# Will this change to a Trainium2 kernel pass its check?

The kernel runs 3 model parts in a row (cnx2, whispe, mpt1b) on the 8 cores of one Trainium2 chip. It is written with Tile and Bass and kept as a source tree under src/, which a build step joins into one file. The check builds it, runs it in the instruction-level simulator with the race detector on, and compares the outputs with a reference. The source before the change passes.

## The change

~~~diff
--- a/src/mpt1b/fold.py
+++ b/src/mpt1b/fold.py
@@ -1,16 +1,18 @@
 from src.common.consts import ALU
-def fold(g, s, n, alone=False, tiles=range(8)):
+def scale(g, s, n, tiles=range(8)):
+    t, L, nc = g.t, g.lanes, g.nc
+    w, cols = t[f"w{n}3"], t["cols3"]
+    marks = {k: L.act.mark(nc.scalar.mul(w[:, k, :], w[:, k, :], cols[:, k:k + 1])) for k in tiles}
+    s.done(marks[tiles[-1]], w, cols)
+    return marks
+def add(g, s, n, marks, tiles):
     t, L, nc = g.t, g.lanes, g.nc
     w, cols = t[f"w{n}3"], t["cols3"]
     for k in tiles:
-        if alone:
-            first = L.dve.mark(nc.vector.tensor_scalar_mul(w[:, k, :], w[:, k, :], cols[:, k:k + 1]))
-        else:
-            first = L.act.mark(nc.scalar.mul(w[:, k, :], w[:, k, :], cols[:, k:k + 1]))
-        L.dve.wait(first)
+        L.dve.wait(marks[k])
         m = L.dve.mark(nc.vector.scalar_tensor_tensor(w[:, k, :], w[:, 8 + k, :], cols[:, 8 + k:9 + k], w[:, k, :], ALU.mult, ALU.add))
     s.done(m, w, cols)
-    if not alone:
-        s.done(first, w, cols)
     return m
+def fold(g, s, n):
+    return add(g, s, n, scale(g, s, n), range(8))
 
--- a/src/schedule.py
+++ b/src/schedule.py
@@ -11,7 +11,7 @@
 from src.common.warm import act_table, warm
 from src.mpt1b import load as load3, mix as mix3, out as out3, qkv as qkv3
 from src.mpt1b.cache import flip
-from src.mpt1b.fold import fold as fold3
+from src.mpt1b import fold as fold3
 from src.mpt1b.scores import scores
 from src.whispe import config as config2, load as load2, mlp, mlp_first
 from src.whispe.attend import Attention
@@ -87,7 +87,7 @@
         down1.down(g, s, 3, only=1, ring="down1 rest")
         for c in range(1, 4):
             flip(g, s, c)
-        fold3(g, s, "q")
+        fold3.fold(g, s, "q")
     st.issue("load.o2", g.wo2, sent=[t["hs2b"]])
     a = g.attention = Attention(g)
     with L.section("whispe.first") as s:
@@ -167,12 +167,13 @@
     with L.section("whispe.owned") as s:
         for c in (4, 5):
             flip(g, s, c, ring="late")
-        fold3(g, s, "k", tiles=range(4))
+        m_k = g.m_k = fold3.scale(g, s, "k")
+        fold3.add(g, s, "k", m_k, range(4))
         mlp_first.owned(g, s, b[0])
     mlp_first.send_owned(g)
     with L.section("whispe.normB") as s:
         m = oproj(g, s, False, b[4])
-        m, _ = pair_norm(g, s, "_B", b[4][:], t["zB"], b[4], [m], keep=t["x2B"])
+        m, _ = pair_norm(g, s, "_B", b[4][:], t["zB"], b[4], [m], keep=t["x2B"], meanwhile=lambda: fold3.add(g, s, "k", m_k, (4, 5)))
         flip(g, s, 6, ring="late", dve_too=False)
         to_mlp = t["zB"], pair_blocks, (b[5], b[6]), [((t["hsBa"], t["hsBb"]), t["cols2"], config2.COL_GM, config2.COL_BM)], ([m], [m])
         to_channels(g, s, *to_mlp, chunks=(0,))
@@ -181,24 +182,22 @@
     for c in "ab":
         g.ex.gather(t["hm" + c][:], t["hsB" + c][:], "R p k c -> S p R k c")
     with L.section("mpt1b.gap") as s:
-        fold3(g, s, "k", tiles=range(4, 8))
         flip(g, s, 7, ring="late", dve_too=False)
         merge(g, s, True, b[0])
-        warm(g, s, 2, b[4], t["wdn2"])
+        warm(g, s, 4, b[4], t["wdn2"])
     st.issue("load.V", load3.out_weights(g) + g.V, sent=[t["hsBa"]])
 def next_token(g):
     t, b, L = g.t, g.banks, g.lanes
     with L.section("mpt1b.queries") as s:
         m = mlp_first.total(g, s)
-        m, _ = pair_norm(g, s, "_3", t["y1A"][:], t["z3"], t["y1A"], [m])
+        m, _ = pair_norm(g, s, "_3", t["y1A"][:], t["z3"], t["y1A"], [m], meanwhile=lambda: fold3.add(g, s, "k", g.m_k, (6, 7)))
         m = qkv3.channels(g, s, b[1:3], [m])
         qkv3.queries(g, s, b[0], m)
     for n in ("y0", "y0B"):
         g.root.collect(n, t[n], 8)
-    with L.section("mpt1b.scores") as s:
-        m_v = fold3(g, s, "v")
+    with L.section("whispe.up") as s:
+        m_v = fold3.fold(g, s, "v")
         mlp.up(g, s, (b[4], b[5], b[7], b[3]))
-        m = scores(g, s, b[1], b[2])
     for c in range(3):
         with L.section(f"whispe.down{c}") as s:
             mlp.down(g, s, c)
@@ -206,6 +205,12 @@
     g.stream.issue("gate.y0", [], sent=[t["yp22"]])
     for n in ("y0", "y0B"):
         g.root.store(n, g.outs[0])
+    with L.section("mpt1b.scores") as s:
+        m = scores(g, s, b[1], b[2])
+    for c in range(2):
+        with L.section(f"whispe.total{c}") as s:
+            mlp.total(g, s, c, b[4])
+        g.root.gather(f"y1{c}", t[f"y1{c}"])
     g.ex.known(*(t[f"V{c}"] for c in range(8)))
     with L.section("mpt1b.mix") as s:
         m = mix3.weights(g, s, b[0], b[2], (*m, qkv3.values(g, s, b[1], m_v)))
@@ -213,10 +218,6 @@
     mix3.send(g)
 def end(g):
     t, b, L = g.t, g.banks, g.lanes
-    for c in range(2):
-        with L.section(f"whispe.total{c}") as s:
-            mlp.total(g, s, c, b[4])
-        g.root.gather(f"y1{c}", t[f"y1{c}"])
     with L.section("mpt1b.project") as s:
         out3.project(g, s, b[0])
     out3.send(g)
~~~

## Review

The diff moves the fold of k into three sections, moves scores after down and totals before mix. This read of src/schedule.py is to find out what stands at the changed lines from 160 to the end, with sends and collects.

~~~text
$ cat -n src/schedule.py | sed -n '160,235p'
160	        a.keep(s, 6)
161	        a.keep(s, 7)
162	    a.send()
163	    down1.send(g, 3)
164	def own_rows(g):
165	    t, b, st, L = g.t, g.banks, g.stream, g.lanes
166	    st.issue("load.wv", g.w3[2:], sent=[t["mixT"]])
167	    with L.section("whispe.owned") as s:
168	        for c in (4, 5):
169	            flip(g, s, c, ring="late")
170	        fold3(g, s, "k", tiles=range(4))
171	        mlp_first.owned(g, s, b[0])
172	    mlp_first.send_owned(g)
173	    with L.section("whispe.normB") as s:
174	        m = oproj(g, s, False, b[4])
175	        m, _ = pair_norm(g, s, "_B", b[4][:], t["zB"], b[4], [m], keep=t["x2B"])
176	        flip(g, s, 6, ring="late", dve_too=False)
177	        to_mlp = t["zB"], pair_blocks, (b[5], b[6]), [((t["hsBa"], t["hsBb"]), t["cols2"], config2.COL_GM, config2.COL_BM)], ([m], [m])
178	        to_channels(g, s, *to_mlp, chunks=(0,))
179	    with L.section("whispe.normB2") as s:
180	        to_channels(g, s, *to_mlp, chunks=(1,))
181	    for c in "ab":
182	        g.ex.gather(t["hm" + c][:], t["hsB" + c][:], "R p k c -> S p R k c")
183	    with L.section("mpt1b.gap") as s:
184	        fold3(g, s, "k", tiles=range(4, 8))
185	        flip(g, s, 7, ring="late", dve_too=False)
186	        merge(g, s, True, b[0])
187	        warm(g, s, 2, b[4], t["wdn2"])
188	    st.issue("load.V", load3.out_weights(g) + g.V, sent=[t["hsBa"]])
189	def next_token(g):
190	    t, b, L = g.t, g.banks, g.lanes
191	    with L.section("mpt1b.queries") as s:
192	        m = mlp_first.total(g, s)
193	        m, _ = pair_norm(g, s, "_3", t["y1A"][:], t["z3"], t["y1A"], [m])
194	        m = qkv3.channels(g, s, b[1:3], [m])
195	        qkv3.queries(g, s, b[0], m)
196	    for n in ("y0", "y0B"):
197	        g.root.collect(n, t[n], 8)
198	    with L.section("mpt1b.scores") as s:
199	        m_v = fold3(g, s, "v")
200	        mlp.up(g, s, (b[4], b[5], b[7], b[3]))
201	        m = scores(g, s, b[1], b[2])
202	    for c in range(3):
203	        with L.section(f"whispe.down{c}") as s:
204	            mlp.down(g, s, c)
205	        mlp.send(g, c)
206	    g.stream.issue("gate.y0", [], sent=[t["yp22"]])
207	    for n in ("y0", "y0B"):
208	        g.root.store(n, g.outs[0])
209	    g.ex.known(*(t[f"V{c}"] for c in range(8)))
210	    with L.section("mpt1b.mix") as s:
211	        m = mix3.weights(g, s, b[0], b[2], (*m, qkv3.values(g, s, b[1], m_v)))
212	        mix3.cache(g, s, b[6], m, lambda: out3.residual(g, s, (b[5], b[7])))
213	    mix3.send(g)
214	def end(g):
215	    t, b, L = g.t, g.banks, g.lanes
216	    for c in range(2):
217	        with L.section(f"whispe.total{c}") as s:
218	            mlp.total(g, s, c, b[4])
219	        g.root.gather(f"y1{c}", t[f"y1{c}"])
220	    with L.section("mpt1b.project") as s:
221	        out3.project(g, s, b[0])
222	    out3.send(g)
223	    g.stream.known(*(t[n] for n in ("wv3", *(f"V{c}" for c in range(8)), "wo3", "rsA", "hma", "hmb", "yr13", "yr20", "yr21", "yr22", "rmix3")))
224	    for c in range(2):
225	        g.root.store_gathered(f"y1{c}", g.outs[1])
226	    with L.section("mpt1b.finish") as s:
227	        out3.finish(g, s)
228	    out3.store(g)
~~~

The lines gave the old order: scores inside the section of line 198, totals in end after mix3.send on line 213. This look is to find out which files make up src/, so that the owners of memory, order and queues can be opened.

~~~text
$ wc -l src/*
    1 src/NAME
  206 src/build.py
    8 src/cnx2/config.py
   49 src/cnx2/conv.py
   14 src/cnx2/down.py
    7 src/cnx2/fold.py
   44 src/cnx2/grn.py
   22 src/cnx2/load.py
   16 src/cnx2/merge.py
   29 src/cnx2/norm.py
   20 src/cnx2/plan.py
   25 src/cnx2/up.py
   34 src/common/arena.py
   50 src/common/consts.py
   23 src/common/exchange.py
   35 src/common/norm.py
   59 src/common/order.py
   22 src/common/partials.py
   42 src/common/root.py
   11 src/common/softmax.py
   30 src/common/stream.py
   41 src/common/transpose.py
    9 src/common/warm.py
   37 src/main.py
   19 src/mpt1b/cache.py
    5 src/mpt1b/config.py
   15 src/mpt1b/fold.py
   20 src/mpt1b/load.py
   46 src/mpt1b/mix.py
   33 src/mpt1b/out.py
   18 src/mpt1b/plan.py
   51 src/mpt1b/qkv.py
   31 src/mpt1b/scores.py
  228 src/schedule.py
   83 src/whispe/attend.py
   11 src/whispe/config.py
   23 src/whispe/load.py
   46 src/whispe/mlp.py
   49 src/whispe/mlp_first.py
   13 src/whispe/oproj.py
   27 src/whispe/plan.py
   30 src/whispe/qkv.py
 1582 total
~~~

The listing names src/common/order.py. This read is to find out what mark, wait, done and section do, since the moved sections rely on them.

~~~text
$ cat -n src/common/order.py | sed -n '1,59p'
1	from contextlib import contextmanager
2	class Lane:
3	    def __init__(self, tc, engine, name):
4	        self.engine, self.sem, self.n, self.base = engine, tc.alloc_semaphore(name), 0, 0
5	    def mark(self, inst):
6	        inst.then_inc(self.sem, 1)
7	        self.n += 1
8	        return self, self.n
9	    def wait(self, *marks):
10	        need = {}
11	        for lane, n in marks:
12	            need[lane] = max(n, need.get(lane, 0))
13	        for lane, n in need.items():
14	            if n > lane.base:
15	                self.engine.wait_ge(lane.sem, n - lane.base)
16	class Ring:
17	    def __init__(self, *slots):
18	        self.slots, self.credits, self.n = slots, [()] * len(slots), 0
19	    def take(self, lane):
20	        at = self.n % len(self.slots)
21	        self.n += 1
22	        lane.wait(*self.credits[at])
23	        return at, self.slots[at]
24	    def give(self, at, *marks):
25	        self.credits[at] = marks
26	class Section:
27	    def __init__(self, settled):
28	        self.table, self.tail, self.settled, self.read = {}, [], settled, {}
29	    def done(self, mark, *tensors):
30	        lane, n = mark
31	        self.read.update({id(t): t for t in tensors if id(t) in self.settled})
32	        tensors = [t for t in tensors if id(t) not in self.settled]
33	        if tensors:
34	            self.table.setdefault((lane.sem, n - lane.base), []).extend(t[:] for t in tensors)
35	    def last(self, lane, *tensors):
36	        self.tail.append((lane, tensors))
37	class Lanes:
38	    def __init__(self, tc):
39	        nc = tc.nc
40	        self.tc = tc
41	        self.pe, self.act, self.dve, self.pool = (
42	            Lane(tc, e, n) for e, n in ((nc.tensor, "pe"), (nc.scalar, "act"), (nc.vector, "dve"), (nc.gpsimd, "pool")))
43	        self.all = (self.pe, self.act, self.dve, self.pool)
44	        self.settled = set()
45	    def settle(self, *tensors):
46	        self.settled |= {id(t) for t in tensors}
47	    @contextmanager
48	    def section(self, name):
49	        s = Section(self.settled)
50	        with self.tc.tile_critical(name=name, done=s.table):
51	            yield s
52	            for lane, tensors in s.tail:
53	                s.done((lane, lane.n), *tensors)
54	            used = [lane for lane in self.all if lane.n > lane.base]
55	            for lane in used:
56	                s.table.setdefault((lane.sem, lane.n - lane.base), [])
57	            s.table.setdefault((used[0].sem, 1), []).extend(t[:] for t in s.read.values())
58	        for lane in self.all:
59	            lane.base = lane.n
~~~

No line read so far shows the memory map of whispe. This read of src/whispe/mlp.py is to find out which banks, rings and tiles up, down and total use.

~~~text
$ cat -n src/whispe/mlp.py | sed -n '1,46p'
1	from src.common.consts import ACT, ALU
2	from src.common.partials import add_terms, tile_sums
3	from src.common.warm import act_table
4	from src.whispe.config import CHUNKS, COL_UP, ROW_DOWN, tile_of
5	def up_term(g, m, kk, bank):
6	    t = g.t
7	    return g.nc.tensor.matmul(bank[:], t["wup2"][:, tile_of(kk), 128 * m:128 * m + 128], t["hm" + "ab"[kk // 4]][:, :, kk % 4, :], start=(kk == 0), stop=(kk == 7))
8	def up(g, s, banks):
9	    for m, bank in enumerate(banks):
10	        for kk in range(4):
11	            up_term(g, m, kk, bank)
12	    for m, bank in enumerate(banks):
13	        for kk in range(4, 8):
14	            mm = up_term(g, m, kk, bank)
15	        gelu(g, s, m, bank, g.lanes.pe.mark(mm))
16	    act_table(g, ACT.Exp)
17	def gelu(g, s, m, bank, mm):
18	    t, L, nc = g.t, g.lanes, g.nc
19	    s.done(mm, t["wup2"], t["hma"], t["hmb"], bank)
20	    L.act.wait(mm)
21	    out, src = t["hid2"][:, m, :].rearrange("p (m r i) -> p r m i", r=8, i=16), bank[:].rearrange("p (r m i) -> p r m i", r=8, i=16)
22	    m_a = L.act.mark(nc.scalar.activation(out, src, ACT.Gelu_apprx_tanh, bias=t["cols2"][:, COL_UP + m:COL_UP + m + 1]))
23	    s.done(m_a, t["hid2"], t["cols2"], bank)
24	def down(g, s, c, *after):
25	    t = g.t
26	    g.lanes.pe.wait(*after)
27	    for n, tile in enumerate(CHUNKS[c]):
28	        m = tile_sums(g, s, lambda k: t["hid2"][:, k, tile * 128:(tile + 1) * 128], t["wdn2"], g.rings["down2"], (t[f"yp2{c}"], n))
29	    s.done(m, t["hid2"], t["wdn2"])
30	def send(g, c):
31	    t = g.t
32	    g.ex.scatter(t[f"yr2{c}"][:], t[f"yp2{c}"][:], "R (S i) t c -> S (R i) t c", sizes={"i": 16})
33	def total(g, s, half, bank):
34	    t, L, nc = g.t, g.lanes, g.nc
35	    rows = slice(32 * half, 32 * half + 32)
36	    places = [slice(64 * h + 32 * half, 64 * h + 32 * half + 32) for h in range(2)]
37	    bias = (lambda h: t["pick"][:, ROW_DOWN, :32], lambda h, cols: t["brows"][:, cols])
38	    if half == 0:
39	        add_terms(g, s, bank, [slice(64 * h + 32, 64 * h + 64) for h in range(2)], [bias], [t["pick"], t["brows"]])
40	    terms, arrived = [bias], []
41	    for c in ((0,), (1, 2))[half]:
42	        arrived.append(t[f"yr2{c}"])
43	        for n, tile in enumerate(CHUNKS[c]):
44	            terms.append((lambda h, k=tile: t["sel"][:, k, rows], lambda h, cols, a=arrived[-1], n=n: a[:, n, cols]))
45	    L.dve.wait(add_terms(g, s, bank, places, terms, [t["pick"], t["brows"], t["sel"], *arrived]))
46	    s.done(L.dve.mark(nc.vector.tensor_tensor(t[f"y1{half}"][:], bank[:], t["x2B"][:], ALU.add)), t[f"y1{half}"], t["x2B"], bank)
~~~

The moved call scores(g, s, b[1], b[2]) stands on line 201 of src/schedule.py. This read of src/mpt1b/scores.py is to find out which tiles, banks and marks it uses and hands on.

~~~text
$ cat -n src/mpt1b/scores.py | sed -n '1,31p'
1	from src.common import softmax
2	from src.common.consts import ALU
3	from src.mpt1b.config import PAST, PER, SCALE
4	def scores(g, s, b_s, b_t):
5	    t, L, nc = g.t, g.lanes, g.nc
6	    pe, act, dve, pool = L.all
7	    S, T, P, D, mx, sm = (t[n] for n in ("S3", "T3", "P3", "D3", "mxT", "smT"))
8	    caches = [t[f"KT{c}"] for c in range(8)]
9	    for h in range(2):
10	        for b in range(64):
11	            c = h * 64 + b
12	            m = nc.tensor.matmul(b_s[:, c:c + 1], caches[b // PER][:, b % PER, h, :, :].rearrange("p q s -> p (q s)"), t["qT3"][:, c:c + 1], start=True, stop=True)
13	    dve.wait(pe.mark(m))
14	    for h in range(2):
15	        c = slice(h * 64, h * 64 + 64)
16	        m = dve.mark(nc.vector.tensor_scalar(S[:, c], b_s[:, c], SCALE, t["bias3"][:, h:h + 1], ALU.mult, ALU.add))
17	    s.done(m, S, b_s, t["bias3"])
18	    nc.tensor.matmul(b_t[:, PAST:PAST + 1], t["prod3"][:], t["ones32"][:, 0:1], start=True, stop=True)
19	    pe.wait(m)
20	    m = pe.mark(nc.tensor.transpose(b_t[:, :PAST], S[:], t["ident32"][:]))
21	    s.done(m, *caches, t["qT3"], t["prod3"], t["ones32"], t["ident32"], S, b_s, b_t)
22	    m = softmax.largest(g, mx, b_t[:, :PAST + 1], m)
23	    s.done(m, mx, b_t)
24	    m = softmax.exponentials(g, T, b_t[:, :PAST + 1], mx, sm, m)
25	    s.done(m, T, mx, sm, b_t)
26	    softmax.inverse(g, sm, m)
27	    m_w = dve.mark(nc.vector.tensor_scalar_mul(P[:], T[:, :PAST], sm[:, 0:1]))
28	    m_d = dve.mark(nc.vector.tensor_scalar(D[:], t["ident"][:], T[:, PAST:PAST + 1], sm[:, 0:1], ALU.mult, ALU.mult))
29	    s.done(m_w, P)
30	    s.done(m_d, D, T, sm, t["ident"])
31	    return m_w, m_d
~~~

The meanwhile callbacks enter pair_norm. This read of src/common/norm.py is to find out at which point meanwhile runs, and what pair_norm does with its return value.

~~~text
$ cat -n src/common/norm.py | sed -n '1,35p'
1	from src.common.consts import ALU
2	EPS = 1e-5
3	def stats_plan(names, region, at):
4	    plan = {}
5	    for n in names:
6	        plan["st" + n], plan["mv" + n], plan["rs" + n] = (region, at, [128, 2, 6]), (region, at + 64, [128, 2]), (region, at + 96, [128, 1])
7	        at += 128
8	    return plan
9	def inverse_root(g, s, rs, var, after):
10	    L, nc = g.lanes, g.nc
11	    L.pool.wait(after)
12	    m = L.pool.mark(nc.gpsimd.tensor_tensor(rs[:], var, g.t["power"][:rs.shape[0], 0:1], ALU.pow))
13	    s.last(L.pool, rs, g.t["power"])
14	    return m
15	def pair_norm(g, s, key, src, z, src_tensor, after=(), keep=None, meanwhile=None):
16	    t, L, nc = g.t, g.lanes, g.nc
17	    act, dve = L.act, L.dve
18	    st, mv, rs = (t[n + key] for n in ("st", "mv", "rs"))
19	    dve.wait(*after)
20	    m = dve.mark(nc.vector.bn_stats(st[:, 0, :], src))
21	    dve.wait(m)
22	    nc.vector.tensor_tensor(st[0:64, 1, :], st[64:128, 0, :], t["eps"][64:128, :], ALU.add)
23	    dve.wait(dve.mark(nc.vector.tensor_tensor(st[64:128, 1, :], st[0:64, 0, :], t["eps"][0:64, :], ALU.add)))
24	    m_k = ()
25	    if keep is not None:
26	        act.wait(m)
27	        m_k = (act.mark(nc.scalar.copy(keep[:], src)),)
28	        s.done(m_k[0], keep, src_tensor)
29	    m_r = inverse_root(g, s, rs, mv[:, 1:2], dve.mark(nc.vector.bn_aggr(mv[:], st[:])))
30	    if meanwhile:
31	        meanwhile()
32	    dve.wait(m_r, *m_k)
33	    m = dve.mark(nc.vector.tensor_scalar(z[:], src if keep is None else keep[:], mv[:, 0:1], rs[:, 0:1], ALU.subtract, ALU.mult))
34	    s.done(m, st, mv, rs, z, src_tensor, t["eps"], *([keep] if m_k else []))
35	    return m, m_k
~~~

The totals move ahead of the mix. This read of src/common/root.py is to find out on which queue gather, collect, store and store_gathered run and on which semaphores they count.

~~~text
$ cat -n src/common/root.py | sed -n '1,42p'
1	from concourse import mybir
2	from concourse.replica_groups import get_cc_xor_peer_info
3	from src.common.consts import BF
4	PARTS = {"y0": (0, 4, (0, 64)), "y0B": (512, 2, (0, 32)), "y10": (0, 2, (0, 64)), "y11": (256, 2, (32, 96))}
5	PLAN = {"land_y10": ("kt", 0, [128, 2, 1024], BF), "land_y11": ("kt", 4096, [128, 2, 1024], BF)}
6	ARRIVALS = tuple(PLAN)
7	def few(mask, n):
8	    bits = [1 << b for b in range(16) if mask >> b & 1][:n]
9	    assert len(bits) == n, (mask, n)
10	    return sum(bits)
11	class Root:
12	    def __init__(self, g):
13	        self.g = g
14	        self.bufs = {n: g.nc.dram_tensor(f"root_{n}", [128 * PARTS[n][1], 1024], BF) for n in ("y0", "y0B")}
15	    def arrivals(self):
16	        return [b[:, :] for b in self.bufs.values()]
17	    def collect(self, name, src, engines):
18	        cc, sem, buf, (_, tiles, starts) = self.g.ex.cc, self.g.ex.slot(), self.bufs[name], PARTS[name]
19	        places = buf[:, :].rearrange("(t r i) (h c) -> r h t i c", r=8, i=16, h=2)
20	        for arm in self.g.tc.SwitchCoreId([mybir.EngineType.Pool], n=128):
21	            rank = arm.logical % 8
22	            to = get_cc_xor_peer_info(arm.logical, rank, node_id_4=arm.node_id_4)
23	            for h in range(2):
24	                cc.remote_dma(places[rank, h], src[starts[h]:starts[h] + 16 * tiles, :], remote_sem=sem, pid=to.peer_pid, routing_id=to.peer_routing_id, dma_engine_mask=few(to.peer_dma_mask, engines))
25	            if rank == 0:
26	                cc.wait_inc(sem, 16 * engines, acquire=[buf[:, :]])
27	    def store(self, name, out):
28	        first, tiles, _ = PARTS[name]
29	        for _ in self.only():
30	            self.g.nc.sync.dma_start(out=out[first:first + 128 * tiles, :], in_=self.bufs[name][:, :])
31	    def gather(self, name, src):
32	        land, (_, tiles, starts) = self.g.t[f"land_{name}"], PARTS[name]
33	        for h in range(2):
34	            self.g.ex.gather(land[:, :, 512 * h:512 * h + 512], src[starts[h]:starts[h] + 16 * tiles, :], "R (t i) c -> S (R i) t c", sizes={"t": tiles}, final=True)
35	    def only(self):
36	        for arm in self.g.tc.SwitchCoreId([mybir.EngineType.SP], n=128):
37	            if arm.logical % 8 == 0:
38	                yield
39	    def store_gathered(self, name, out):
40	        first, tiles, _ = PARTS[name]
41	        for _ in self.only():
42	            self.g.nc.sync.dma_start(out=out[first:first + 128 * tiles, :].rearrange("(t p) c -> p t c", p=128), in_=self.g.t[f"land_{name}"][:])
~~~

The tiles of mpt1b are unread so far. This read of src/mpt1b/plan.py is to find out where wk3, q, score and mix tiles lie, and who shares those bytes.

~~~text
$ cat -n src/mpt1b/plan.py | sed -n '1,18p'
1	from src.common.consts import BF, F32
2	from src.mpt1b.config import CHUNKS, PER
3	PLAN = {
4	    **{f"K{c}": ("ks", 4096 * c, [128, PER, 2, 128], BF) for c in range(CHUNKS)},
5	    **{f"V{c}": ("ks", 4096 * c, [128, PER, 2, 128], BF) for c in range(CHUNKS)},
6	    **{f"KT{c}": ("kt", 4096 * c, [128, PER, 2, 2, 64], BF) for c in range(CHUNKS)},
7	    "wq3": ("wa", 0, [128, 16, 256], BF), "wk3": ("wa", 8192, [128, 16, 256], BF), "wv3": ("d", 0, [128, 16, 256], BF),
8	    "wo3": ("yr", 0, [128, 16, 256], BF),
9	    "rmix3": ("h1", 8192, [128, 8, 128], BF), "ry2": ("hd", 0, [128, 8, 128], BF),
10	    "z3": ("s1", 0, [128, 512], BF),
11	    "h3a": ("s1", 1024, [128, 4, 64], BF), "h3b": ("s1", 1536, [128, 4, 64], BF),
12	    "qT3": ("s1", 3072, [128, 128], BF), "prod3": ("s1", 3328, [128, 128], F32), "vT3": ("s1", 3840, [128, 128], F32),
13	    "S3": ("s1", 4352, [128, 128], F32), "T3": ("wb", 0, [128, 129], F32), "P3": ("wb", 544, [128, 128], BF),
14	    "D3": ("wb", 800, [128, 128], BF), "mix3": ("wb", 1056, [128, 128], BF), "pT3": ("s1", 11584, [128, 2, 64, 2], BF),
15	    "o3": ("wb", 1312, [128, 128], BF), "y1r": ("wb", 2048, [128, 4, 128], BF), "y2": ("s1", 8992, [128, 8, 128], BF),
16	    "rows3": ("const", 7424, [16, 128], BF), "mxT": ("s1", 11520, [128, 1], F32), "smT": ("s1", 11552, [128, 1], F32),
17	}
18	ARRIVALS = ("rmix3", "ry2")
~~~

Line 5 of root.py puts land_y10 and land_y11 at kt 0 and 4096, where line 6 of mpt1b/plan.py puts KT0 and KT1, and line 12 of scores.py reads them. This read of src/common/exchange.py is to find out whether a gather waits for the receiver to be done with the landing place.

~~~text
$ cat -n src/common/exchange.py | sed -n '1,23p'
1	GROUPS = [list(range(8))]
2	class Exchange:
3	    def __init__(self, cc, nc):
4	        self.cc, self.nc, self.next, self.last = cc, nc, 0, []
5	    def known(self, *loads):
6	        self.nc.gpsimd.keepalive_nop([self.nc.gpsimd.lower_ap(t[:]) for t in loads])
7	    def slot(self):
8	        self.next += 1
9	        return self.cc.sems[self.next - 1]
10	    def _send(self, dst, src, alone=False, final=False, **how):
11	        sem = self.slot()
12	        if final:
13	            self.last.append((self.slot(), src))
14	            how["local_sem"] = self.last[-1][0]
15	        inc = self.cc.remote_dma_broadcast_einops(dst, src, remote_sem=sem, **how)
16	        self.cc.wait_inc(sem, inc, acquire=[dst], block_collective=alone)
17	    def finish(self):
18	        for sem, src in self.last:
19	            self.cc.wait_inc(sem, self.nc.gpsimd.remote_dma_broadcast_local_sem_inc, acquire_for_writing=[src], block_collective=True)
20	    def gather(self, dst, src, pattern, sizes=None, alone=False, final=False, **how):
21	        self._send(dst, src, alone, final, repeat=pattern, sizes=sizes, **how)
22	    def scatter(self, dst, src, pattern, sizes=None, alone=False):
23	        self._send(dst, src, alone, rearrange=pattern, sizes=sizes)
~~~

Lines 10 to 19 of exchange.py show a send and a wait_inc on arrivals, and no wait for the receiver. Hazards now named: peers writing land_y10 over KT0 before the receiver's scores, bank 2 and bank 4 between down2 and the moved parts, done marks of wk3. This read of src/common/partials.py is to find out how the down2 ring and add_terms take banks and when the totals wait on them.

~~~text
$ cat -n src/common/partials.py | sed -n '1,22p'
1	def tile_sums(g, s, lhs, w, ring, out):
2	    L, nc = g.lanes, g.nc
3	    for h, (lane, copy) in enumerate(((L.dve, nc.vector.tensor_copy), (L.act, nc.scalar.copy))):
4	        cols = slice(512 * h, 512 * h + 512)
5	        at, bank = ring.take(L.pe)
6	        for m in range(4):
7	            mm = nc.tensor.matmul(bank[:], lhs(m), w[:, m, cols], start=(m == 0), stop=(m == 3))
8	        mm = L.pe.mark(mm)
9	        lane.wait(mm)
10	        m = lane.mark(copy(out[0][:, out[1], cols], bank[:]))
11	        ring.give(at, m)
12	        s.done(mm, bank)
13	        s.done(m, bank, out[0])
14	    return mm
15	def add_terms(g, s, bank, places, terms, tensors):
16	    L, nc = g.lanes, g.nc
17	    for n, (lhs, rhs) in enumerate(terms):
18	        for h, rows in enumerate(places):
19	            m = nc.tensor.matmul(bank[rows, :], lhs(h), rhs(h, slice(512 * h, 512 * h + 512)), start=(n == 0), stop=(n == len(terms) - 1))
20	    m = L.pe.mark(m)
21	    s.done(m, bank, *tensors)
22	    return m
~~~

The fold hazard is still open. This read of src/mpt1b/qkv.py is to find out which marks guard wk3 and wv3 in queries and values, and the banks they use.

~~~text
$ cat -n src/mpt1b/qkv.py | sed -n '1,51p'
1	from src.common.consts import ALU, BF
2	from src.common.transpose import pair_blocks
3	from src.mpt1b.config import SCALE
4	from src.whispe.config import tile_of
5	def slope_bias(g):
6	    t = g.t
7	    for q in range(2):
8	        g.nc.gpsimd.iota(t["dist3"][64 * q:64 * q + 64, :], pattern=[[0, 1]], base=q - 128, channel_multiplier=2, allow_small_or_imprecise_dtypes=True)
9	    g.nc.vector.tensor_scalar_mul(t["bias3"][:], t["slope3"][:], t["dist3"][:, 0:1])
10	    g.lanes.settle(t["bias3"])
11	def channels(g, s, banks, after):
12	    t, L, nc = g.t, g.lanes, g.nc
13	    marks = []
14	    L.pe.wait(*after)
15	    for c, (lane, copy) in enumerate(((L.dve, nc.vector.tensor_copy), (L.act, nc.scalar.copy))):
16	        ps, out = banks[c][:].bitcast(BF), t["h3" + "ab"[c]]
17	        for at, pieces in pair_blocks(c)[1]:
18	            off = pieces[0][0]
19	            m = nc.tensor.transpose(ps[:, off:off + 128], t["z3"][:, at:at + 128], t["ident"][:])
20	        lane.wait(L.pe.mark(m))
21	        marks.append(lane.mark(copy(out[:].rearrange("p k q -> p (k q)"), ps[:, :256])))
22	        s.done(marks[c], out, banks[c])
23	    s.last(L.pe, t["z3"], t["ident"], *banks)
24	    return marks
25	def project(g, out, n, h):
26	    for kk in range(8):
27	        src = g.t["h3" + "ab"[kk // 4]][:, kk % 4, :]
28	        m = g.nc.tensor.matmul(out, g.t[f"w{n}3"][:, tile_of(kk), 128 * h:128 * h + 128], src, start=(kk == 0), stop=(kk == 7))
29	    return m
30	def queries(g, s, bank, after):
31	    t, L, nc = g.t, g.lanes, g.nc
32	    L.pe.wait(*after)
33	    for i, n in enumerate("qk"):
34	        for h in range(2):
35	            m = project(g, bank[:, (2 * i + h) * 64:(2 * i + h) * 64 + 64], n, h)
36	    L.dve.wait(L.pe.mark(m))
37	    L.dve.wait(L.dve.mark(nc.vector.tensor_copy(t["qT3"][:], bank[:, 0:128])))
38	    m = L.dve.mark(nc.vector.scalar_tensor_tensor(t["prod3"][:], bank[:, 128:256], SCALE, t["qT3"][:], ALU.mult, ALU.mult))
39	    s.done(m, t["qT3"], t["prod3"], bank)
40	    s.last(L.pe, *(t[n] for n in ("wq3", "wk3", "h3a", "h3b")), bank)
41	def values(g, s, bank, after):
42	    t, L, nc = g.t, g.lanes, g.nc
43	    L.pe.wait(after)
44	    for h in range(2):
45	        m = project(g, bank[:, 64 * h:64 * h + 64], "v", h)
46	    m = L.pe.mark(m)
47	    s.done(m, t["wv3"], t["h3a"], t["h3b"], bank)
48	    L.act.wait(m)
49	    m = L.act.mark(nc.scalar.copy(t["vT3"][:], bank[:, 0:128]))
50	    s.done(m, t["vT3"], bank)
51	    return m
~~~

The weightiest hazard is a peer's y10 or y11 arriving over KT0 or KT1 while nothing orders the receiver's score matmuls before it. What does the check report on the changed kernel?

## Verdict

1. The change moves scores behind the three mlp.down sections and sends, moves both totals and root gathers ahead of mix, and splits the fold of wk3.
2. root.py line 5 puts land_y10 at kt 0 and land_y11 at kt 4096. mpt1b/plan.py line 6 puts KT0 and KT1 there. scores.py line 12 reads them on PE. root.py line 34 broadcasts from each core into the peers.
3. Before: a peer's total needs yr20, or yr21 and yr22 (mlp.py lines 41 and 42). Each receiver sent those partials after its scores matmuls, which stood ahead of down on PE. So a peer's gather followed the receiver's reads.
4. Now: partials leave before the scores. A peer's gather follows the peer's own scores, not the receiver's. exchange.py lines 15 and 16 send without a release.
5. Fold: scale's ACT marks cross sections; order.py line 14 drops such waits, and w is declared through done, so Tile likely orders them. In queries, the DVE add precedes z3 and PE waits for z3 (norm.py lines 30 to 33, qkv.py lines 14 and 32). The fold hazard is closed there.
6. Banks 1, 2 and 4 are declared through done; tile_critical was not read, so this stays open, likely safe.
7. Step 4 weighs most: likely a race.

Forecast: data race.

## The check

~~~text
tile_stack_cnx2_whispe_mpt1b.py: 40 modules, 1420 lines
E   concourse.bass_interp.WorkerRaceCondition: Worker process crashed during simulation: 1 (exit code 1), 2 (exit code 1), 3 (exit code 1), 4 (exit code 1), 5 (exit code 1), 6 (exit code 1), 7 (exit code 1), 8 (exit code 1)
E   Worker 1 raised bass_rust.RaceCondition: Multi-core race on timed_kernel/land_y10_278: prior op issued by core 0, current op issued by core 3 (detected on core 0)
E   WRITE(timed_kernel/land_y10_278) without proper synchronization with prior op READ(timed_kernel/KT0_246) which is core 0 PE instruction #911, but this WRITE is only synchronized with core 0 PE instructions through #894.
E   Prior Instruction I-3038 :  PE Matmult out=[dt.float32@bank1_set:[[512, 128], [1, 1]]] in=[dt.bfloat16@timed_kernel/qT3_263_set:[[128, 128], [1, 1]], dt.bfloat16@timed_kernel/KT0_246_set:[[2048, 128], [1, 128]]] start_tensor_calc=True stop_tensor_calc=True tile_size=(128, 128) tile_position=(0, 0)  layer=timed_kernel
E   Current Instruction I-3203 :  PL RemoteDMABroadcastHostgenTriggerAnt wait:S[pe]>=126 out=[dt.bfloat16@timed_kernel/land_y10_278_set:[[2048, 128], [1024, 2], [1, 512]]] in=[dt.bfloat16@timed_kernel/y10_208_set:[[512, 32], [1, 512]]] contiguous_bytes=1024 remote_sem=173 remote_sem_name=collective_27_88 local_sem_update=SyncUpdate(sync_type='semaphore', id=174, ant_name='collective_28_88', update_mode='sem-add-imm', update_value=16, update_reg=None) src_stride_d=0 src_stride_i=4194304 src_stride_j=262144 dst_stride_s=4194304 dst_stride_i=2048 dst_stride_j=262144 dim_i=2 dim_j=16 dst_shared=False cce=0 cce_dtype=0 replica_group_size=8 port_peer_only=False  layer=timed_kernel
E   Prior READ AP: PhysicalAccessPattern(ap=[[2048, 128], [1, 128]], offset=0, dtype=dt.bfloat16, dynamic_ap_info=None, memref='timed_kernel/KT0_246', memsetref='timed_kernel/KT0_246_set', shape_register=None, bass_ap=None)
E   Current WRITE AP: PhysicalAccessPattern(ap=[[2048, 16], [1024, 2], [1, 512]], offset=98304, dtype=dt.bfloat16, dynamic_ap_info=None, memref='timed_kernel/land_y10_278', memsetref='timed_kernel/land_y10_278_set', shape_register=None, bass_ap=None)
E   Shadow view of prior READ:1713
E   Shadow view of current WRITE:2357
E   Prior Instruction Traceback:
E     File "test_sim_stack_cnx2_whispe_mpt1b.py", line 1161, in test_tile_stack_cnx2_whispe_mpt1b
E       _rtest()
E     File "test_sim_stack_cnx2_whispe_mpt1b.py", line 867, in test_tile_stack_cnx2_whispe_mpt1b
E       _ret = tile_stack_cnx2_whispe_mpt1b_kernel(tc, ins, outs)
E     File "src/main.py:37, in tile_stack_cnx2_whispe_mpt1b_kernel
E       schedule__run(g)
E     File "src/schedule.py:28, in schedule__run
E       schedule__next_token(g)
E     File "src/schedule.py:209, in schedule__next_token
E       m = mpt1b_scores__scores(g, s, b[1], b[2])
E     File "src/mpt1b/scores.py:12, in mpt1b_scores__scores
E       m = nc.tensor.matmul(b_s[:, c:c + 1], caches[b // mpt1b_config__PER][:, b % mpt1b_config__PER, h, :, :].rearrange("p q s -> p (q s)"), t["qT3"][:, c:c + 1], start=True, stop=True)
E   Current Instruction Traceback:
E     File "test_sim_stack_cnx2_whispe_mpt1b.py", line 1161, in test_tile_stack_cnx2_whispe_mpt1b
E       _rtest()
E     File "test_sim_stack_cnx2_whispe_mpt1b.py", line 867, in test_tile_stack_cnx2_whispe_mpt1b
E       _ret = tile_stack_cnx2_whispe_mpt1b_kernel(tc, ins, outs)
E     File "src/main.py:37, in tile_stack_cnx2_whispe_mpt1b_kernel
E       schedule__run(g)
E     File "src/schedule.py:28, in schedule__run
E       schedule__next_token(g)
E     File "src/schedule.py:213, in schedule__next_token
E       g.root.gather(f"y1{c}", t[f"y1{c}"])
E     File "src/common/root.py:34, in gather
E       self.g.ex.gather(land[:, :, 512 * h:512 * h + 512], src[starts[h]:starts[h] + 16 * tiles, :], "R (t i) c -> S (R i) t c", sizes={"t": tiles}, final=True)
E     File "src/common/exchange.py:21, in gather
E       self._send(dst, src, alone, final, repeat=pattern, sizes=sizes, **how)
E     File "src/common/exchange.py:15, in _send
E       inc = self.cc.remote_dma_broadcast_einops(dst, src, remote_sem=sem, **how)
E     File "concourse/tile.py", line 989, in remote_dma_broadcast_einops
E     File "concourse/bass.py", line 830, in remote_dma_broadcast_einops
E   (The other workers' errors are in this exception's `raised`, and on stderr.)
1 failed
~~~

## Finding the cause

The output names core 3 writing land_y10 over KT0 on core 0, synchronised through PE instruction 894 while the score matmul is 911. Region wa at 0 holds wq3, which qkv.py line 35 reads in queries. This look is to find out the complete list of lines in src/ that name region wa or wq3.

~~~text
$ grep -rnE '"wa"|wq3|"wk3|w\{n\}3' src
src/mpt1b/plan.py:7:    "wq3": ("wa", 0, [128, 16, 256], BF), "wk3": ("wa", 8192, [128, 16, 256], BF), "wv3": ("d", 0, [128, 16, 256], BF),
src/mpt1b/fold.py:4:    w, cols = t[f"w{n}3"], t["cols3"]
src/mpt1b/fold.py:10:    w, cols = t[f"w{n}3"], t["cols3"]
src/mpt1b/load.py:13:    return [(t[f"w{n}3"], [(t[f"w{n}3"][:, k:k + 4, :], ins[f"mpt1b_w_{n}"][:, :].rearrange("(k p) n -> p k n", p=128)[:, k:k + 4, :]) for k in range(0, 16, 4)]) for n in "qkv"]
src/mpt1b/qkv.py:28:        m = g.nc.tensor.matmul(out, g.t[f"w{n}3"][:, tile_of(kk), 128 * h:128 * h + 128], src, start=(kk == 0), stop=(kk == 7))
src/mpt1b/qkv.py:40:    s.last(L.pe, *(t[n] for n in ("wq3", "wk3", "h3a", "h3b")), bank)
src/cnx2/plan.py:4:    "wup1a": ("wa", 0, [128, 4, 512], BF), "wup1b": ("wa", 4096, [128, 4, 512], BF), "wdn1": ("wa", 8192, [128, 4, 1024], BF),
src/schedule.py:106:    g.ex.known(*(t[n] for n in ("K3", "K4", "K5", "wqkv2", "wq3", "wo2a", "wo2b")))
src/common/arena.py:6:    ("wa", 16384),
~~~

The previous lines leave open whether the output part of mpt1b touches the landings or y1. This read of src/mpt1b/out.py is to find out what residual, project, finish and store read and write.

~~~text
$ cat -n src/mpt1b/out.py | sed -n '1,33p'
1	from src.common.consts import ALU
2	def residual(g, s, banks):
3	    t, L, nc = g.t, g.lanes, g.nc
4	    for h in range(2):
5	        m = L.pe.mark(nc.tensor.matmul(banks[h][:], t["selrow"][:, h, :], t["y1A"][:], start=True, stop=True))
6	        s.done(m, t["selrow"], t["y1A"], banks[h])
7	        L.act.wait(m)
8	        for q in range(2):
9	            qp, src = slice(64 * q, 64 * q + 64), banks[h][:].rearrange("p (r q c) -> p q r c", q=2, c=128)
10	            m = L.act.mark(nc.scalar.copy(t["y1r"][qp, 2 * h:2 * h + 2, :], src[qp, q]))
11	        s.done(m, t["y1r"], banks[h])
12	def project(g, s, bank):
13	    t, L, nc = g.t, g.lanes, g.nc
14	    for k in range(16):
15	        for q in range(2):
16	            m = nc.tensor.matmul(bank[64 * q:64 * q + 64, :128], t["rmix3"][:, k // 2, (k % 2) * 64:(k % 2) * 64 + 64], t["wo3"][:, k, 128 * q:128 * q + 128], start=(k == 0), stop=(k == 15))
17	    m = L.pe.mark(m)
18	    s.done(m, t["rmix3"], t["wo3"], bank)
19	    L.dve.wait(m)
20	    s.done(L.dve.mark(nc.vector.tensor_copy(t["o3"][:], bank[:, :128])), t["o3"], bank)
21	def send(g):
22	    g.ex.gather(g.t["ry2"][:], g.t["o3"][:], "R p c -> S p R c", final=True)
23	    g.ex.finish()
24	def finish(g, s):
25	    t, L, nc = g.t, g.lanes, g.nc
26	    for j in (0, 4):
27	        m = L.dve.mark(nc.vector.tensor_tensor(t["y2"][:, j:j + 4, :], t["ry2"][:, j:j + 4, :], t["y1r"][:], ALU.add))
28	    s.done(m, t["y2"], t["ry2"], t["y1r"])
29	def store(g):
30	    rows = g.outs[2][:, :].rearrange("s (r q c) -> q s r c", q=2, c=128)
31	    for _ in g.root.only():
32	        for q in range(2):
33	            g.nc.sync.dma_start(out=rows[q], in_=g.t["y2"][64 * q:64 * q + 64, :, :])
~~~

The message quoted comes from worker 1 and names KT0. This look at check.log is to find out which other tensors the workers named in race messages.

~~~text
$ grep -rnE 'without proper synchronization|Multi-core race on|SemaphoreRace' check.log
31:bass_rust.RaceCondition: Multi-core race on timed_kernel/land_y10_278: prior op issued by core 7, current op issued by core 3 (detected on core 7)
97:bass_rust.RaceCondition: Multi-core race on timed_kernel/land_y10_278: prior op issued by core 4, current op issued by core 3 (detected on core 4)
163:bass_rust.RaceCondition: Multi-core race on timed_kernel/land_y10_278: prior op issued by core 5, current op issued by core 3 (detected on core 5)
229:bass_rust.RaceCondition: Multi-core race on timed_kernel/land_y10_278: prior op issued by core 1, current op issued by core 3 (detected on core 1)
295:bass_rust.RaceCondition: Multi-core race on timed_kernel/land_y10_278: prior op issued by core 3, current op issued by core 4 (detected on core 3)
361:bass_rust.RaceCondition: Multi-core race on timed_kernel/land_y10_278: prior op issued by core 2, current op issued by core 3 (detected on core 2)
427:bass_rust.RaceCondition: Multi-core race on timed_kernel/land_y10_278: prior op issued by core 0, current op issued by core 3 (detected on core 0)
493:bass_rust.RaceCondition: Multi-core race on timed_kernel/land_y10_278: prior op issued by core 6, current op issued by core 3 (detected on core 6)
558:E   Worker 1 raised bass_rust.RaceCondition: Multi-core race on timed_kernel/land_y10_278: prior op issued by core 0, current op issued by core 3 (detected on core 0)
559:E   WRITE(timed_kernel/land_y10_278) without proper synchronization with prior op READ(timed_kernel/KT0_246) which is core 0 PE instruction #911, but this WRITE is only synchronized with core 0 PE instructions through #894.
~~~

The plans of layer 1 are unread so far. This read of src/cnx2/plan.py is to find out which tiles of the first layer lie in region wa.

~~~text
$ cat -n src/cnx2/plan.py | sed -n '1,20p'
1	from src.cnx2.config import CHUNKS, OWN, ROWS
2	from src.common.consts import BF, F32
3	PLAN = {
4	    "wup1a": ("wa", 0, [128, 4, 512], BF), "wup1b": ("wa", 4096, [128, 4, 512], BF), "wdn1": ("wa", 8192, [128, 4, 1024], BF),
5	    "xw": ("hd", 0, [124, 1024], BF), "hid1": ("hd", 2048, [128, 4, 768], BF),
6	    "diag": ("d", 0, [128, 56, 128], BF),
7	    **{f"{n}1{c}": (region, 2048 * tiles[0], [128, len(tiles), 1024], BF) for n, region in (("yp", "d"), ("yr", "yr")) for c, tiles in enumerate(CHUNKS)},
8	    **{f"h1{c}": ("h1", 128 * ROWS * c, [128, 8, 8, ROWS], BF) for c in range(OWN // ROWS)},
9	    "xT0": ("s1", 0, [128, 4, 102], BF), "xT1": ("s1", 832, [128, 4, 102], BF), "z1": ("s1", 1664, [96, 1024], BF),
10	    "hs1": ("s1", 3712, [128, OWN // ROWS, 8, ROWS], BF),
11	    "xr1": ("s1", 5248, [96, 1024], BF), "ls1": ("s1", 7296, [128, 1024], BF),
12	    "rows1": ("s1", 9344, [72, 128], BF), "move": ("s1", 9600, [128, 102], BF), "move32": ("s1", 11040, [128, 102], F32),
13	    "junk1": ("s1", 9856, [128, 8 * ROWS], BF),
14	    "st1": ("s1", 10624, [96, 2, 6], F32), "mv1": ("s1", 10688, [96, 2], F32), "rs1": ("s1", 10720, [96, 1], F32),
15	    "nm1": ("s1", 10752, [96, 1], F32), "sq1": ("s1", 10368, [128, 4 * OWN // ROWS], F32), "size1": ("s1", 10816, [128, 4], F32),
16	    "part1": ("s1", 10848, [128, 1], F32), "allp1": ("s1", 10880, [128, 1], F32), "mine1": ("s1", 12096, [1, 1], F32), "tot1": ("s1", 10912, [128, 4], F32),
17	    "inv1": ("s1", 10944, [128, 1], F32), "sc1": ("s1", 10976, [128, 4], F32), "gs1": ("s1", 11008, [128, 4], F32),
18	    "y0": ("s2", 0, [128, 512], BF), "y0B": ("s2", 1024, [64, 512], BF),
19	}
20	ARRIVALS = (*(f"h1{c}" for c in range(OWN // ROWS)), "allp1", "yr10", "yr11", "yr12", "yr13")
~~~

The lists show a race on land_y10 on all eight cores, with KT0 printed as the prior read for core 0; region wa holds wq3 at 0, and plan lines name only wup1a, wup1b, wdn1, wq3 and wk3 there. queries reads wq3 on PE in a section ahead of down. Does the kernel pass with both landings in the bytes of wq3?

The message names a write of land_y10 issued by core 3 and a read of KT0 by core 0 PE instruction 911, while the write is ordered with core 0 PE only through 894. root.py line 5 places land_y10 at kt 0 and land_y11 at kt 4096, the bytes of KT0 and KT1 in mpt1b/plan.py line 6. A peer's gather follows its total, which needs yr20 from each core. The change moved scores in schedule.py behind the three down sections, so a core sends its partials before its scores matmuls at scores.py line 12, and a peer may write over KT0 first. In region wa, wq3 is last read by queries, at qkv.py line 35, ahead of the down matmuls on PE, so the partials still prove that read done.

~~~diff
--- a/src/common/root.py
+++ b/src/common/root.py
@@ -2,7 +2,7 @@
 from concourse.replica_groups import get_cc_xor_peer_info
 from src.common.consts import BF
 PARTS = {"y0": (0, 4, (0, 64)), "y0B": (512, 2, (0, 32)), "y10": (0, 2, (0, 64)), "y11": (256, 2, (32, 96))}
-PLAN = {"land_y10": ("kt", 0, [128, 2, 1024], BF), "land_y11": ("kt", 4096, [128, 2, 1024], BF)}
+PLAN = {"land_y10": ("wa", 0, [128, 2, 1024], BF), "land_y11": ("wa", 4096, [128, 2, 1024], BF)}
 ARRIVALS = tuple(PLAN)
 def few(mask, n):
     bits = [1 << b for b in range(16) if mask >> b & 1][:n]
~~~

The check likely passes: the landings take 4096 bytes each at wa 0 and wa 4096, inside the 8192 bytes of wq3, whose PE reads stand before the down matmuls. The race on land_y10 likely disappears, and land_y11 likely shows none.

~~~text
tile_stack_cnx2_whispe_mpt1b.py: 40 modules, 1420 lines
Relative error of output 0 in the simulator: 2.859e-03
Relative error of output 1 in the simulator: 4.533e-03
Relative error of output 2 in the simulator: 5.919e-03
1 passed
~~~

## Why

The change moved scores in src/schedule.py behind the three mlp.down sections and their sends, and the totals with the y1 gathers ahead of mix. A core's yp2 sends thus stand before its own score matmuls, which read KT0 (src/mpt1b/scores.py line 12). A peer's total for y10 takes yr20; its gather then writes the receiver's land_y10, which src/common/root.py line 5 had placed over KT0 at kt 0. The run reported a RaceCondition: core 3's write was ordered with core 0's PE only through instruction 894, while the read was 911. Moving both landings to wa, over wq3, passed; the runs isolate neither land_y11 nor the two moves. In these runs, landings held where the receiver's reads of the overlaid bytes stood ahead of the partials the sender's total needed, and land_y10 failed where they followed.

Read before the verdict: src/schedule.py:160-235, src/common/order.py:1-59, src/whispe/mlp.py:1-46, src/mpt1b/scores.py:1-31, src/common/norm.py:1-35, src/common/root.py:1-42, src/mpt1b/plan.py:1-18, src/common/exchange.py:1-23, src/common/partials.py:1-22, src/mpt1b/qkv.py:1-51.
